# Will this change to a Trainium2 kernel pass its check?

The kernel runs 3 model parts in a row (fastc, vitl, phimoe) on the 8 cores of one Trainium2 chip. It is written with Tile and Bass and kept as a source tree under src/, which a build step joins into one file. The check builds it, runs it in the instruction-level simulator with the race detector on, and compares the outputs with a reference. The source before the change passes.

## The change

~~~diff
--- a/src/common/attend.py
+++ b/src/common/attend.py
@@ -29,7 +29,7 @@
             for k, (h, lo, hi) in enumerate(s.fills[g]):
                 f.red.wait(nc.tensor, at + k - RING + 1)
                 dst = rows[(at + k) % RING][:, 0 : hi - lo]
-                f.fill.up(nc.tensor.matmul(dst, lhsT=s.q(h, j)[0:E] if heads == 1 else s.q(h, j), rhs=s.keys(h)[:, lo:hi], start=True, stop=True))
+                f.fill.up(nc.tensor.matmul(dst, lhsT=s.raw(h, j), rhs=s.keys(h)[:, lo:hi], start=True, stop=True))
         def turn(j, what):
             f.took.wait(nc.tensor, turns["n"])
             turns["n"] += 1
@@ -55,8 +55,8 @@
             if heads == 2:
                 for (h, keys), bank in zip(group, banks):
                     base, width = s.heads[h], len(keys)
-                    rhs = shift[j % 2][base : base + 1, :].unsqueeze(1).to_broadcast([1, width, P])
-                    nc.tensor.matmul(bank[:, 0 : width * P], lhsT=kit.ones[base : base + 1, 0:P], rhs=rhs, start=True, stop=False)
+                    rhs = shift[j % 2][base : base + E, :].unsqueeze(1).to_broadcast([E, width, P])
+                    nc.tensor.matmul(bank[:, 0 : width * P], lhsT=kit.first[base : base + E, :], rhs=rhs, start=True, stop=False)
             for i in range(max(len(keys) for _, keys in group)):
                 for (h, keys), bank in zip(group, banks):
                     if i < len(keys):
@@ -71,11 +71,16 @@
                 for i in range(s.k_tiles):
                     inst = nc.tensor.matmul(out[:, h * (E + 1) : (h + 1) * (E + 1)], lhsT=prob[j % 2][:, h * s.k_tiles + i, :], rhs=s.value(h, i), start=i == 0, stop=i == s.k_tiles - 1)
             f.pv.up(inst)
-        for _ in range(s.warm):
-            nc.tensor.matmul(stack[0][:], lhsT=kit.ones[:, 0:P], rhs=kit.ones[:], start=True, stop=True)
+        def warm(n, bank):
+            for _ in range(n):
+                nc.tensor.matmul(bank, lhsT=kit.ones[:, 0:P], rhs=kit.ones[:, 0 : bank.shape[1]], start=True, stop=True)
+        warm(s.warm, stack[0][:])
         lag = {"fill": 0, "neg": 1, "put": 1, "pv": 2, "back": 3}
         steps = [(what, t - lag[what], g) for t in range(tiles + 3) for what, g in s.order if 0 <= t - lag[what] < tiles]
+        idle = {("fill", 0): 5, ("fill", 1): 3}
         for what, j, g in steps:
+            if what == "neg" and ("fill", j) in idle:
+                warm(idle["fill", j], out[:])
             {"fill": lambda: fill(j, g), "neg": lambda: turn(j, "neg"), "put": lambda: put(j, g), "pv": lambda: pv(j), "back": lambda: turn(j, "back")}[what]()
         order = [spec for group in s.fills for spec in group]
         for j in range(tiles + 2):
--- a/src/common/consts.py
+++ b/src/common/consts.py
@@ -7,6 +7,10 @@
     make_identity(nc, kit.ident[:])
     kit.ones = zone.tile("ones", [P, 512], BF)
     nc.vector.memset(kit.ones[:], 1.0)
+    kit.first = zone.tile("first", [P, P], BF)
+    nc.vector.memset(kit.first[:], 0.0)
+    for base in (0, 64):
+        nc.vector.memset(kit.first[base : base + 1, :], 1.0)
     kit.power = zone.tile("power", [P, 1], F32)
     nc.vector.memset(kit.power[:], -0.5)
 def signed_swap(kit, zone, half, name):
--- a/src/common/stream.py
+++ b/src/common/stream.py
@@ -10,16 +10,9 @@
         self.kit, self.loads = kit, loads
         self.tiles, self.next, self.released, self.finished = {}, 0, 0, set()
         self.sems = [kit.tc.alloc_semaphore(f"stream{i}") for i in range(FLIGHTS)]
-        self.go, self.copied = kit.tc.alloc_semaphore("stream_go"), kit.tc.alloc_semaphore("stream_copied")
-        self.gone, self.seen = 0, 0
-        self.scratch = kit.arena.const.tile("stream_scratch", [1, 8], BF)
+        self.arrived = None
     def arrival(self, ap):
-        nc = self.kit.nc
-        self.gone += 1
-        with self.kit.tc.tile_critical(name=f"arrival{self.gone}", done={(self.copied, 1): [self.scratch]}):
-            nc.gpsimd.tensor_copy(self.scratch[:, 0:1], ap).then_inc(self.copied, 1)
-            nc.gpsimd.wait_ge(self.copied, 1)
-            nc.gpsimd.sem_inc(self.go, 1)
+        self.arrived = ap
     def refill(self, upto=None):
         limit = min(len(self.loads), self.released + SLOTS, upto or len(self.loads))
         while self.next < limit:
@@ -31,9 +24,9 @@
         sem = self.sems[self.next % FLIGHTS]
         done = {}
         with kit.tc.tile_critical(name=f"load{self.next}", done=done):
-            if self.seen < self.gone:
-                kit.nc.sync.wait_ge(self.go, self.gone)
-                self.seen = self.gone
+            if self.arrived is not None:
+                kit.nc.sync.keepalive_nop([kit.nc.sync.lower_ap(self.arrived)])
+                self.arrived = None
             for at, shape, ap in load.pieces:
                 size = 1
                 for n in shape:
--- a/src/fastc/attn.py
+++ b/src/fastc/attn.py
@@ -16,8 +16,8 @@
     shape = Shape(
         name="fa", heads=[0], q_tiles=10, k_tiles=10, scale=0.125, order=ORDER, warm=12,
         fills=[[(0, 0, 512)], [(0, 512, 1024)], [(0, 1024, 1280)]], stacks=[[(0, range(0, 4))], [(0, range(4, 8))], [(0, range(8, 10))]],
-        q=lambda h, j: q[:, j * P : (j + 1) * P], keys=lambda h: k[0 : C.E].rearrange("p r c -> p (r c)"),
-        k=lambda h, i: k[:, i, 0:P] if i < 8 else ka[:, i - 8, :], value=lambda h, i: v[:, i, :], row=lambda j: q[C.E :, j * P : (j + 1) * P],
+        q=lambda h, j: q[:, j * P : (j + 1) * P], raw=lambda h, j: q[:, j * P : (j + 1) * P], keys=lambda h: k[:].rearrange("p r c -> p (r c)"),
+        k=lambda h, i: k[:, i, 0:P] if i < 8 else ka[:, i - 8, :], value=lambda h, i: v[:, i, :], row=lambda j: q[C.E : C.E + 1, j * P : (j + 1) * P],
         values=lambda out: out[:, 0 : C.E].unsqueeze(1), sums=lambda out: out[:, C.E :], tiles=[q, k, env.ka, v, mixed],
     )
     attend(kit, shape, zone, lambda j: mixed[:, SHIFT + j * P : SHIFT + (j + 1) * P], env.bv[:])
--- a/src/fastc/qkv.py
+++ b/src/fastc/qkv.py
@@ -39,9 +39,11 @@
         nc.scalar.copy(out=send[:], in_=v[:].rearrange("p (h e) -> p h e", e=C.E))
 def qkv(kit, env, tiles, zone, keep):
     nc, cols = kit.nc, env.cols
-    env.q, env.k = keep.tile("fq", [C.E + 1, C.T], BF), keep.tile("fk", [C.E + 1, 8, C.OWN], BF)
-    env.ka, env.v = keep.tile("fka", [C.E + 1, 2, 8, 16], BF), keep.tile("fv", [P, 10, C.E + 1], BF)
+    env.q, env.k = keep.tile("fq", [P, C.T], BF), keep.tile("fk", [P, 8, C.OWN], BF)
+    env.ka, env.v = keep.tile("fka", [P, 2, 8, 16], BF), keep.tile("fv", [P, 10, C.E + 1], BF)
     nc.gpsimd.memset(env.v[:, :, C.E : C.E + 1], 1.0)
+    for t in (env.q, env.k, env.ka):
+        nc.gpsimd.memset(t[C.E :], 0.0)
     nc.gpsimd.memset(env.k[C.E : C.E + 1, :, :], 1.0)
     nc.gpsimd.memset(env.ka[C.E : C.E + 1, :, :, :], 1.0)
     h = normed(kit, zone, NORM, [x[:] for x in tiles], C.OWNED, C.OWN, C.KC, lambda c: cols("g_a", c), lambda c: cols("b_a", c), C.EPS, "qkv", early=True)
--- a/src/vitl/attn.py
+++ b/src/vitl/attn.py
@@ -13,7 +13,7 @@
     shape = Shape(
         name="va", heads=[0, C.E], q_tiles=8, k_tiles=8, scale=0.125, order=ORDER, warm=12,
         fills=halves(0, 512) + halves(512, 1024), stacks=[[(0, range(4)), (1, range(4))], [(0, range(4, 8)), (1, range(4, 8))]],
-        q=lambda h, j: q[part(h), j, :], keys=lambda h: k[part(h)].rearrange("p r c -> p (r c)"), k=lambda h, i: k[part(h), i, :],
+        q=lambda h, j: q[part(h), j, :], raw=lambda h, j: q[part(h), j, :], keys=lambda h: k[part(h)].rearrange("p r c -> p (r c)"), k=lambda h, i: k[part(h), i, :],
         value=lambda h, i: v[:, i, 1 + 65 * h : 66 + 65 * h], row=None,
         values=lambda out: out[:, 1:129].rearrange("p (h e) -> p h e", h=2), sums=lambda out: out[:, 0:130:129], tiles=[q, k, v, mixed],
     )
~~~

## Review

The diff rewrites fills, shift matmuls and warm-up in src/common/attend.py. Which semaphores order the fill ring, the out bank and the stack banks?

~~~text
$ cat -n src/common/attend.py | sed -n '1,80p'
1	from src.common.base import BF, F32, P, Act, Alu
2	from src.common.flow import Flows
3	E = 64
4	RING = 3
5	class Shape:
6	    def __init__(self, **fields):
7	        self.__dict__.update(fields)
8	def attend(kit, s, zone, mixed, bias):
9	    tc, nc, arena, n = kit.tc, kit.nc, kit.arena, s.name
10	    heads, tiles = len(s.heads), s.q_tiles
11	    if not hasattr(kit, "attend_flows"):
12	        kit.attend_flows = Flows(kit, "at", ("fill", "red", "neg", "turn", "took", "stack", "exp", "pv", "inv", "mix"))
13	    rows, stack = (arena.banks(f"{n}_{kind}", [P, 512], F32, range(at, at + RING)) for kind, at in (("rows", 0), ("stack", 3)))
14	    out, turned = arena.bank(n + "_out", [P, heads * (E + 1)], F32, 6), arena.bank(n + "_turn", [P, P], F32, 7)
15	    fills, stacks = sum(map(len, s.fills)), sum(map(len, s.stacks))
16	    top = [zone.tile(f"{n}_top{i}", [P, fills], F32) for i in range(3)]
17	    negm = [zone.tile(f"{n}_negm{i}", [P, heads], BF) for i in range(3)]
18	    shift = [zone.tile(f"{n}_shift{i}", [P, P], BF) for i in range(2)] if heads == 2 else []
19	    prob = [zone.tile(f"{n}_prob{i}", [P, heads * s.k_tiles, P], BF) for i in range(2)]
20	    inv = [zone.tile(f"{n}_inv{i}", [P, heads], F32) for i in range(2)]
21	    mix = [zone.tile(f"{n}_mix{i}", [P, heads * E], BF) for i in range(2)]
22	    used = [*rows, *stack, out, turned, *top, *negm, *shift, *prob, *inv, *mix]
23	    done = {}
24	    with tc.tile_critical(name=n, done=done):
25	        f = kit.attend_flows.start()
26	        shifted, turns = {}, {"n": 0}
27	        def fill(j, g):
28	            at = fills * j + sum(map(len, s.fills[:g]))
29	            for k, (h, lo, hi) in enumerate(s.fills[g]):
30	                f.red.wait(nc.tensor, at + k - RING + 1)
31	                dst = rows[(at + k) % RING][:, 0 : hi - lo]
32	                f.fill.up(nc.tensor.matmul(dst, lhsT=s.q(h, j)[0:E] if heads == 1 else s.q(h, j), rhs=s.keys(h)[:, lo:hi], start=True, stop=True))
33	        def turn(j, what):
34	            f.took.wait(nc.tensor, turns["n"])
35	            turns["n"] += 1
36	            if what == "neg":
37	                f.neg.wait(nc.tensor, j + 1)
38	                shifted[j] = turns["n"]
39	                if heads == 1:
40	                    inst = nc.tensor.matmul(turned[E : E + 1, :], lhsT=negm[j % 3][:], rhs=kit.ident[:], start=True, stop=True)
41	                else:
42	                    for h, base in enumerate(s.heads):
43	                        inst = nc.tensor.matmul(turned[base : base + E, :], lhsT=negm[j % 3][:, h : h + 1].to_broadcast([P, E]), rhs=kit.ident[:], start=True, stop=True)
44	            else:
45	                f.mix.wait(nc.tensor, j + 1)
46	                inst = nc.tensor.matmul(turned[0 : heads * E, :], lhsT=mix[j % 2][:], rhs=kit.ident[:], start=True, stop=True)
47	            f.turn.up(inst)
48	        def put(j, g):
49	            at = stacks * j + sum(map(len, s.stacks[:g]))
50	            f.took.wait(nc.tensor, shifted[j])
51	            group = s.stacks[g]
52	            for k in range(len(group)):
53	                f.exp.wait(nc.tensor, at + k - RING + 1)
54	            banks = [stack[(at + k) % RING] for k in range(len(group))]
55	            if heads == 2:
56	                for (h, keys), bank in zip(group, banks):
57	                    base, width = s.heads[h], len(keys)
58	                    rhs = shift[j % 2][base : base + 1, :].unsqueeze(1).to_broadcast([1, width, P])
59	                    nc.tensor.matmul(bank[:, 0 : width * P], lhsT=kit.ones[base : base + 1, 0:P], rhs=rhs, start=True, stop=False)
60	            for i in range(max(len(keys) for _, keys in group)):
61	                for (h, keys), bank in zip(group, banks):
62	                    if i < len(keys):
63	                        last = i == len(keys) - 1
64	                        inst = nc.tensor.matmul(bank[:, i * P : (i + 1) * P], lhsT=s.k(h, keys[i]), rhs=s.q(h, j), start=heads == 1, stop=heads == 1 or last)
65	                        if last:
66	                            f.stack.up(inst)
67	        def pv(j):
68	            f.exp.wait(nc.tensor, stacks * (j + 1))
69	            f.mix.wait(nc.tensor, j)
70	            for h in range(heads):
71	                for i in range(s.k_tiles):
72	                    inst = nc.tensor.matmul(out[:, h * (E + 1) : (h + 1) * (E + 1)], lhsT=prob[j % 2][:, h * s.k_tiles + i, :], rhs=s.value(h, i), start=i == 0, stop=i == s.k_tiles - 1)
73	            f.pv.up(inst)
74	        for _ in range(s.warm):
75	            nc.tensor.matmul(stack[0][:], lhsT=kit.ones[:, 0:P], rhs=kit.ones[:], start=True, stop=True)
76	        lag = {"fill": 0, "neg": 1, "put": 1, "pv": 2, "back": 3}
77	        steps = [(what, t - lag[what], g) for t in range(tiles + 3) for what, g in s.order if 0 <= t - lag[what] < tiles]
78	        for what, j, g in steps:
79	            {"fill": lambda: fill(j, g), "neg": lambda: turn(j, "neg"), "put": lambda: put(j, g), "pv": lambda: pv(j), "back": lambda: turn(j, "back")}[what]()
80	        order = [spec for group in s.fills for spec in group]
~~~

Lines 13-14 put rows in banks 0-2, stack in 3-5, out in 6, turned in 7; line 69 holds pv(j) until the mix count reaches j. Hazards: warm matmuls on out before neg 1 against pv(0) and its reader; row E of q read by fill while the shift row is written. Which engines read out and write the rows?

~~~text
$ cat -n src/common/attend.py | sed -n '80,150p'
80	        order = [spec for group in s.fills for spec in group]
81	        for j in range(tiles + 2):
82	            if j < tiles:
83	                for k, (h, lo, hi) in enumerate(order):
84	                    at = fills * j + k
85	                    f.fill.wait(nc.vector, at + 1)
86	                    f.red.up(nc.vector.tensor_reduce(out=top[j % 3][:, k : k + 1], in_=rows[at % RING][:, 0 : hi - lo], axis=kit.X, op=Alu.max))
87	                nc.vector.wait_ge(f.red.sem, fills * (j + 1))
88	                view = top[j % 3][:].rearrange("p (a h) -> p h a", h=heads)
89	                f.neg.up(nc.vector.tensor_reduce(out=negm[j % 3][:], in_=view, axis=kit.X, op=Alu.max, negate=True))
90	            if 0 <= j - 2 < tiles:
91	                i = j - 2
92	                f.pv.wait(nc.vector, i + 1)
93	                nc.vector.reciprocal(inv[i % 2][:], s.sums(out)).then_inc(f.inv.sem, 1)
94	                f.inv.count += 1
95	                nc.vector.wait_ge(f.inv.sem, i + 1)
96	                view = mix[i % 2][:].rearrange("p (h e) -> p h e", h=heads)
97	                f.mix.up(nc.vector.tensor_tensor(out=view, in0=s.values(out), in1=inv[i % 2][:].unsqueeze(2).to_broadcast([P, heads, E]), op=Alu.mult))
98	        nc.scalar.activation(out=negm[2][0:1, 0:1], in_=kit.ones[0:1, 0:1], func=Act.Exp)
99	        turns = 0
100	        for what, j, g in steps:
101	            if what in ("neg", "back"):
102	                turns += 1
103	                f.turn.wait(nc.scalar, turns)
104	                if what == "back":
105	                    f.took.up(nc.scalar.activation(out=mixed(j), in_=turned[0 : heads * E, :], func=Act.Identity, bias=bias))
106	                elif heads == 1:
107	                    f.took.up(nc.scalar.copy(out=s.row(j), in_=turned[E : E + 1, :]))
108	                else:
109	                    f.took.up(nc.scalar.copy(out=shift[j % 2][:], in_=turned[:]))
110	            if what == "put":
111	                at = stacks * j + sum(map(len, s.stacks[:g]))
112	                f.pv.wait(nc.scalar, j - 1)
113	                for k, (h, keys) in enumerate(s.stacks[g]):
114	                    f.stack.wait(nc.scalar, at + k + 1)
115	                    w = len(keys)
116	                    first = h * s.k_tiles + keys[0]
117	                    src = stack[(at + k) % RING][:, 0 : w * P].rearrange("p (i q) -> p i q", i=w)
118	                    f.exp.up(nc.scalar.activation(out=prob[j % 2][:, first : first + w, :], in_=src, func=Act.Exp, scale=s.scale))
119	        done.update(kit.attend_flows.done("took", [*used, *s.tiles]))
~~~

The shape in the diff names ORDER, q, k, ka and row, which the previous lines of attend.py use as s.order, s.q and s.k. Does ORDER in src/fastc/attn.py place pv before neg?

~~~text
$ cat -n src/fastc/attn.py | sed -n '1,50p'
1	from concourse import bass
2	from src.common.attend import Shape, attend
3	from src.common.base import BF, F32, P, Alu
4	from src.common.exchange import scatter
5	from src.common.project import down
6	from src.fastc import config as C
7	SHIFT = 4
8	OUT = (0, 1)
9	ORDER = [("fill", 0), ("neg", 0), ("fill", 1), ("pv", 0), ("fill", 2), ("put", 0), ("put", 1), ("back", 0), ("put", 2)]
10	def attention(kit, env, tiles, zone, keep):
11	    nc, q, k, v = kit.nc, env.q, env.k, env.v
12	    mixed = keep.tile("mixed", [C.E, C.T + 2 * SHIFT], BF)
13	    nc.gpsimd.memset(mixed[:, 0:SHIFT], 0.0)
14	    nc.gpsimd.memset(mixed[:, SHIFT + C.T :], 0.0)
15	    ka = env.ka[:].rearrange("p t r i -> p t (r i)")
16	    shape = Shape(
17	        name="fa", heads=[0], q_tiles=10, k_tiles=10, scale=0.125, order=ORDER, warm=12,
18	        fills=[[(0, 0, 512)], [(0, 512, 1024)], [(0, 1024, 1280)]], stacks=[[(0, range(0, 4))], [(0, range(4, 8))], [(0, range(8, 10))]],
19	        q=lambda h, j: q[:, j * P : (j + 1) * P], keys=lambda h: k[0 : C.E].rearrange("p r c -> p (r c)"),
20	        k=lambda h, i: k[:, i, 0:P] if i < 8 else ka[:, i - 8, :], value=lambda h, i: v[:, i, :], row=lambda j: q[C.E :, j * P : (j + 1) * P],
21	        values=lambda out: out[:, 0 : C.E].unsqueeze(1), sums=lambda out: out[:, C.E :], tiles=[q, k, env.ka, v, mixed],
22	    )
23	    attend(kit, shape, zone, lambda j: mixed[:, SHIFT + j * P : SHIFT + (j + 1) * P], env.bv[:])
24	    window = keep.tile("window", [C.E, 8, C.WIN], BF)
25	    def windows(first, step, width):
26	        m = mixed[:, first : first + width]
27	        return bass.AP(m.tensor, m.offset, [list(m.ap[0]), [step, 8], [1, width]])
28	    scatter(kit, [(window[:, :, 0:136], "p R c", windows(SHIFT + 252, 128, 136), "p S c"),
29	                  (window[:, :, 136 : C.WIN], "p R c", windows(SHIFT - 4, 32, 40), "p S c")])
30	    env.stream.arrival(window[0:1, 0, 136:137])
31	    env.stream.refill()
32	    wo = env.stream.get("o")[0 : C.E, :].rearrange("p (h n) -> p h n", h=8)
33	    y0, y1 = (kit.arena.bank(f"fo_y{t}", [n, C.D], F32, OUT[t]) for t, n in enumerate((P, 96)))
34	    groups = [[(y0[:], slice(C.B0, C.B0 + P))], [(y1[0:64, :], C.T1A), (y1[64:96, :], C.T1B)]]
35	    down(kit, groups, lambda c, part: window[:, c, part], lambda c: wo[:, c, :], 8, env.rows["o"][:])
36	    env.stream.done("o")
37	    env.stream.refill()
38	    news = []
39	    for t, (x, y) in enumerate(zip(tiles, (y0, y1))):
40	        new = keep.tile(f"fo_x{t}", x.shape, F32)
41	        nc.vector.tensor_tensor(out=new[:], in0=y[:], in1=x[:], op=Alu.add)
42	        news.append(new)
43	    return news
~~~

Line 9 runs neg 1 at t=2 ahead of pv 0 in the fastc order, so the warm writes precede pv(0) there; vitl is open. New hazards: memset rows of q, k, ka against their fill, and stream loads losing the go semaphore. How does stream.py order its loads?

~~~text
$ cat -n src/common/stream.py | sed -n '1,70p'
1	from src.common.arena import SLOTS
2	from src.common.base import BF, P
3	SLOT = 4096
4	FLIGHTS = 6
5	class Load:
6	    def __init__(self, key, *pieces):
7	        self.key, self.pieces = key, pieces
8	class Stream:
9	    def __init__(self, kit, loads):
10	        self.kit, self.loads = kit, loads
11	        self.tiles, self.next, self.released, self.finished = {}, 0, 0, set()
12	        self.sems = [kit.tc.alloc_semaphore(f"stream{i}") for i in range(FLIGHTS)]
13	        self.go, self.copied = kit.tc.alloc_semaphore("stream_go"), kit.tc.alloc_semaphore("stream_copied")
14	        self.gone, self.seen = 0, 0
15	        self.scratch = kit.arena.const.tile("stream_scratch", [1, 8], BF)
16	    def arrival(self, ap):
17	        nc = self.kit.nc
18	        self.gone += 1
19	        with self.kit.tc.tile_critical(name=f"arrival{self.gone}", done={(self.copied, 1): [self.scratch]}):
20	            nc.gpsimd.tensor_copy(self.scratch[:, 0:1], ap).then_inc(self.copied, 1)
21	            nc.gpsimd.wait_ge(self.copied, 1)
22	            nc.gpsimd.sem_inc(self.go, 1)
23	    def refill(self, upto=None):
24	        limit = min(len(self.loads), self.released + SLOTS, upto or len(self.loads))
25	        while self.next < limit:
26	            self._issue()
27	    def _issue(self):
28	        kit, load = self.kit, self.loads[self.next]
29	        tile = kit.arena.ring.tile(f"w{self.next}", [P, SLOT], BF, at=self.next % SLOTS * 2 * SLOT)
30	        self.tiles[load.key] = tile
31	        sem = self.sems[self.next % FLIGHTS]
32	        done = {}
33	        with kit.tc.tile_critical(name=f"load{self.next}", done=done):
34	            if self.seen < self.gone:
35	                kit.nc.sync.wait_ge(self.go, self.gone)
36	                self.seen = self.gone
37	            for at, shape, ap in load.pieces:
38	                size = 1
39	                for n in shape:
40	                    size *= n
41	                dst = tile[0 : ap.shape[0], at : at + size]
42	                if len(shape) == 2:
43	                    dst = dst.rearrange("p (a b) -> p a b", b=shape[1])
44	                kit.nc.sync.dma_start(out=dst, in_=ap).then_inc(sem, 16)
45	            done[(sem, 16 * len(load.pieces))] = [tile]
46	        self.next += 1
47	    def get(self, key):
48	        return self.tiles[key]
49	    def done(self, *keys):
50	        self.finished.update(keys)
51	        while self.released < len(self.loads) and self.loads[self.released].key in self.finished:
52	            self.released += 1
~~~

The fastc attention calls stream.arrival at line 30 and scatter at line 28, and q, k, ka come from env. Which lines of src/ use ORDER, arrival, refill, the exchange calls, kit.first, and the tiles q, k, ka, and which file calls attention per layer?

~~~text
$ grep -rnE 'ORDER|arrival\(|refill\(|scatter\(|gather\(|env\.(q|k|ka)\b|attention\(|qkv\(|kit\.first|def exchange|alltoall' src
src/vitl/layer.py:23:    qkv(kit, env, y0, arena.left.restart(), keep)
src/vitl/layer.py:24:    env.stream.arrival(env.v[0:1, 0, 2:3])
src/vitl/layer.py:25:    env.stream.refill()
src/vitl/layer.py:29:    x = attention(kit, env, y0, arena.left.restart(), keep)
src/vitl/layer.py:34:    gather(kit, [(full[:, :].rearrange("(r p) c -> p r c", p=P), "p R c", y1[:], "p c")])
src/vitl/mlp.py:23:            stream.refill()
src/vitl/attn.py:7:ORDER = [("fill", 0), ("neg", 0), ("pv", 0), ("fill", 1), ("put", 0), ("back", 0), ("put", 1)]
src/vitl/attn.py:8:def attention(kit, env, y0, zone, keep):
src/vitl/attn.py:9:    nc, q, k, v = kit.nc, env.q, env.k, env.v
src/vitl/attn.py:14:        name="va", heads=[0, C.E], q_tiles=8, k_tiles=8, scale=0.125, order=ORDER, warm=12,
src/vitl/attn.py:22:    scatter(kit, [(mine[:], "p R c", mixed[:], "p S c")])
src/vitl/attn.py:23:    env.stream.arrival(mine[0:1, 0, 0:1])
src/vitl/attn.py:24:    env.stream.refill()
src/vitl/attn.py:32:    env.stream.refill()
src/vitl/qkv.py:18:def qkv(kit, env, y0, zone, keep):
src/vitl/qkv.py:20:    env.q, env.k, env.v = keep.tile("vq", [P, 8, P], BF), keep.tile("vk", [P, 8, P], BF), keep.tile("vv", [P, 8, SLOT], BF)
src/vitl/qkv.py:45:    scatter(kit, [(env.q[:], "p R c", sends["q"][:], "p S c"), (env.k[:], "p R c", sends["k"][:], "p S c")],
src/schedule.py:18:        stream.refill(upto=8)
src/common/stream.py:16:    def arrival(self, ap):
src/common/stream.py:23:    def refill(self, upto=None):
src/common/exchange.py:3:def scatter(kit, *sets):
src/common/exchange.py:5:def gather(kit, *sets):
src/phimoe/layer.py:34:    env.stream.refill()
src/phimoe/layer.py:38:    q, v = qkv(kit, env, h, keys, zone)
src/phimoe/finish.py:17:    gather(kit, [(every[:], "(R i) c", part[:], "i c")])
src/phimoe/qkv.py:16:    gather(kit, [(every[:], "p R k c", send[:], "p k c")])
src/phimoe/qkv.py:24:def qkv(kit, env, h, keys, zone):
src/fastc/layer.py:48:    qkv(kit, env, x, arena.left.restart(), arena.keep)
src/fastc/layer.py:49:    env.stream.refill(upto=16)
src/fastc/layer.py:54:    x = attention(kit, env, x, arena.left.restart(), arena.right)
src/fastc/layer.py:57:    env.stream.refill()
src/fastc/layer.py:64:    gather(kit, [(a, "p R c", y[1][C.A_ROWS, :], "p c"), (b, "p R c", y[0][:], "p c")])
src/fastc/attn.py:9:ORDER = [("fill", 0), ("neg", 0), ("fill", 1), ("pv", 0), ("fill", 2), ("put", 0), ("put", 1), ("back", 0), ("put", 2)]
src/fastc/attn.py:10:def attention(kit, env, tiles, zone, keep):
src/fastc/attn.py:11:    nc, q, k, v = kit.nc, env.q, env.k, env.v
src/fastc/attn.py:15:    ka = env.ka[:].rearrange("p t r i -> p t (r i)")
src/fastc/attn.py:17:        name="fa", heads=[0], q_tiles=10, k_tiles=10, scale=0.125, order=ORDER, warm=12,
src/fastc/attn.py:21:        values=lambda out: out[:, 0 : C.E].unsqueeze(1), sums=lambda out: out[:, C.E :], tiles=[q, k, env.ka, v, mixed],
src/fastc/attn.py:28:    scatter(kit, [(window[:, :, 0:136], "p R c", windows(SHIFT + 252, 128, 136), "p S c"),
src/fastc/attn.py:30:    env.stream.arrival(window[0:1, 0, 136:137])
(54 lines in all)
~~~

The fastc attention imports scatter from src/common/exchange.py. Hazard: an arrival that is now a sync-engine keepalive placed ahead of the stream loads. How is a received tile marked written?

~~~text
$ cat -n src/common/exchange.py | sed -n '1,60p'
1	from src.common.base import CORES
2	GROUP = [list(range(CORES))]
3	def scatter(kit, *sets):
4	    return _run(kit, sets, "rearrange")
5	def gather(kit, *sets):
6	    return _run(kit, sets, "repeat")
7	def _run(kit, sets, form):
8	    tc, waits = kit.tc, []
9	    with tc.collective(replica_groups=GROUP, sems=len(sets), shared_outs=[move[0] for moves in sets for move in moves]) as cc:
10	        for sem, moves in zip(cc.sems, sets):
11	            total = 0
12	            for dst, dst_dims, src, src_dims in moves:
13	                total += cc.remote_dma_broadcast_einops(dst, src, remote_sem=sem, sizes={"R": CORES, "S": CORES}, **{form: f"R {src_dims} -> S {dst_dims}"})
14	            waits.append(cc.wait_inc(sem, total, acquire=[move[0] for move in moves]))
15	    return waits
~~~

Vitl line 7 also has neg 0 and neg 1 ahead of pv 0. The collective takes destinations as shared outputs and acquires them at wait_inc. In the fastc qkv, which writers fill q, k and ka, are memsets of rows 64 on ahead of the collective, and what does the exchange write?

~~~text
$ cat -n src/fastc/qkv.py | sed -n '1,80p'
1	from src.common.base import BF, F32, P, Act, Alu
2	from src.common.exchange import scatter
3	from src.common.norm import normed
4	from src.fastc import config as C
5	NORM, QK, OTHER, V = (0, 1), (2, 3, 4), (5, 6, 7), (0, 1)
6	GROUPS = ((0, 3), (3, 3), (6, 2))
7	def interleave(kit, env, zone):
8	    w = zone.tile("w_qk", [P, C.KC, C.HEADS, 2, C.E], BF)
9	    for t in range(2):
10	        raw = env.stream.get("qk")[:, t * 2048 : (t + 1) * 2048].rearrange("p (k h e) -> p k h e", k=4, e=C.E)
11	        kit.nc.gpsimd.tensor_copy(w[:, :, :, t, :], raw)
12	    env.stream.done("qk")
13	    env.w_qk = w[:].rearrange("p k h t e -> p k h (t e)")
14	def rotated(kit, env, h, zone, send):
15	    nc, arena = kit.nc, kit.arena
16	    x, sin = zone.tile("qk_x", [P, C.HEADS, C.OWN], BF), zone.tile("qk_sin", [P, C.HEADS, C.OWN], BF)
17	    cos = zone.tile("qk_cos", [P, C.HEADS, C.OWN], BF)
18	    spread = lambda t, n: t[:].unsqueeze(1).to_broadcast([P, n, C.OWN])
19	    for i, (g, n) in enumerate(GROUPS):
20	        qk = arena.bank(f"qk_ps{g}", [P, n, C.OWN], F32, QK[i])
21	        for j in range(n):
22	            nc.tensor.matmul(qk[:, j, :], lhsT=env.row_qk[:, (g + j) * P : (g + j + 1) * P], rhs=kit.ones[0:1, 0 : C.OWN], start=True, stop=False)
23	            for k in range(C.KC):
24	                nc.tensor.matmul(qk[:, j, :], lhsT=env.w_qk[:, k, g + j, :], rhs=h[:, k, :], start=False, stop=k == C.KC - 1)
25	        part = slice(g, g + n)
26	        nc.scalar.copy(out=x[:, part, :], in_=qk[:])
27	        nc.vector.tensor_tensor(out=cos[:, part, :], in0=x[:, part, :], in1=spread(env.rotation.cos, n), op=Alu.mult)
28	        other = arena.bank(f"qk_sw{g}", [P, n, C.OWN], F32, OTHER[i])
29	        nc.tensor.matmul(other[:], lhsT=env.swap[:], rhs=x[:, part, :], start=True, stop=True)
30	        nc.vector.tensor_tensor(out=sin[:, part, :], in0=other[:], in1=spread(env.rotation.sin, n), op=Alu.mult)
31	        nc.vector.tensor_tensor(out=send[:, part, :], in0=sin[:, part, :], in1=cos[:, part, :], op=Alu.add)
32	def values(kit, env, h, sends):
33	    nc, arena = kit.nc, kit.arena
34	    wv = env.stream.get("vp")[:, 0:2048].rearrange("p (k n) -> p k n", k=4)
35	    for bank, cols_of, send in ((V[0], slice(0, P), sends[0]), (V[1], slice(P, C.OWN), sends[1])):
36	        v = arena.bank(f"v_ps{bank}", [cols_of.stop - cols_of.start, C.D], F32, bank)
37	        for k in range(C.KC):
38	            nc.tensor.matmul(v[:], lhsT=h[:, k, cols_of], rhs=wv[:, k, :], start=k == 0, stop=k == C.KC - 1)
39	        nc.scalar.copy(out=send[:], in_=v[:].rearrange("p (h e) -> p h e", e=C.E))
40	def qkv(kit, env, tiles, zone, keep):
41	    nc, cols = kit.nc, env.cols
42	    env.q, env.k = keep.tile("fq", [C.E + 1, C.T], BF), keep.tile("fk", [C.E + 1, 8, C.OWN], BF)
43	    env.ka, env.v = keep.tile("fka", [C.E + 1, 2, 8, 16], BF), keep.tile("fv", [P, 10, C.E + 1], BF)
44	    nc.gpsimd.memset(env.v[:, :, C.E : C.E + 1], 1.0)
45	    nc.gpsimd.memset(env.k[C.E : C.E + 1, :, :], 1.0)
46	    nc.gpsimd.memset(env.ka[C.E : C.E + 1, :, :, :], 1.0)
47	    h = normed(kit, zone, NORM, [x[:] for x in tiles], C.OWNED, C.OWN, C.KC, lambda c: cols("g_a", c), lambda c: cols("b_a", c), C.EPS, "qkv", early=True)
48	    qk, vb, va = zone.tile("s_qk", [P, C.HEADS, C.OWN], BF), zone.tile("s_vb", [P, C.HEADS, C.E], BF), zone.tile("s_va", [32, C.HEADS, C.E], BF)
49	    rotated(kit, env, h, zone, qk)
50	    values(kit, env, h, (vb, va))
51	    q = env.q[0 : C.E, :]
52	    first = [(q[:, 256:].rearrange("p (r c) -> p r c", c=P), "p R c", qk[0:64, :, 0:P], "p S c"),
53	             (q[:, 0:256].rearrange("p (r c) -> p r c", c=32), "p R c", qk[0:64, :, P:], "p S c"),
54	             (env.k[0 : C.E, :, :], "p R c", qk[64:P, :, :], "p S c")]
55	    then = [(env.v[:, 0:8, 0:64], "p R c", vb[:], "p S c")]
56	    for t in range(2):
57	        then.append((env.v[:, 8 + t, 0:64], "(R i) c", va[16 * t : 16 * t + 16], "i S c"))
58	    scatter(kit, first, then)
59	    a = env.k[0 : C.E, :, P:].rearrange("p r (t i) -> p t r i", t=2)
60	    for t in range(2):
61	        nc.gpsimd.tensor_copy(env.ka[0 : C.E, t, :, :], a[:, t, :, :])
62	    env.stream.arrival(env.v[0:1, 8, 0:1])
~~~

The grep showed src/fastc/layer.py calling qkv with arena.keep, attention with arena.right, and refill at lines 49 and 57. Is the ap kept in self.arrived still alive when the next load is issued?

~~~text
$ cat -n src/fastc/layer.py | sed -n '25,75p'
25	    more = columns(kit).load(const, temp, 0, [nc.gpsimd])
26	    env.rotation = Rotation(kit, const, temp, 1)
27	    for key, name in (("f2", "b_f2down"), ("o", "b_o"), ("pw2", "b_pw2"), ("pw1", "b_pw1")):
28	        env.rows[key] = load_row(kit, const, "row_" + key, ins["fastc_" + name], nc.gpsimd)
29	    env.row_qk = const.tile("row_qk", [1, 2 * C.D], BF)
30	    both = env.row_qk[:].rearrange("p (h t e) -> p h t e", t=2, e=C.E)
31	    for t, name in enumerate("qk"):
32	        nc.gpsimd.dma_start(out=both[:, :, t, :], in_=row(ins["fastc_b_" + name]).rearrange("p (h e) -> p h e", e=C.E))
33	    env.rows["g_out"], env.rows["b_out"] = (load_row(kit, temp, "row_" + n, ins["fastc_" + n], nc.gpsimd) for n in ("g_out", "b_out"))
34	    env.bv = load_column(kit, const, "fbv", ins["fastc_b_v"], nc.gpsimd)
35	    env.swap = signed_swap(kit, const, 32, "swap32")
36	    env.mask = halo_mask(kit, const)
37	    return more
38	def run(kit, env):
39	    arena = kit.arena
40	    x = ffn(kit, env, "f1", env.x, C.WINDOW, C.WIN, PARTS, arena.left, arena.keep)
41	    more = prepare(kit, env, arena.const, arena.right)
42	    interleave(kit, env, arena.right)
43	    env.cols = more.turn()
44	    env.rotation.turn()
45	    env.half_bias = arena.const.tile("half_bias", [P, C.KC], F32)
46	    at = env.cols.at["b_pw1"] + C.KC
47	    kit.nc.gpsimd.tensor_scalar(out=env.half_bias[:], in0=env.cols.tile[:, at : at + C.KC], scalar1=0.5, scalar2=None, op0=Alu.mult)
48	    qkv(kit, env, x, arena.left.restart(), arena.keep)
49	    env.stream.refill(upto=16)
50	    for n, bank in (("g_out", 4), ("b_out", 5)):
51	        setattr(env, n, arena.const.tile("f" + n, [P, C.D], BF))
52	        spread_row(kit, getattr(env, n)[:], env.rows[n], bank, n)
53	    env.diag = diagonals(kit, arena.right.restart(), env.cols)
54	    x = attention(kit, env, x, arena.left.restart(), arena.right)
55	    x = conv(kit, env, x, arena.left.restart(), arena.keep.restart())
56	    x = ffn(kit, env, "f2", x, C.OWNED, C.OWN, OWN_PARTS, arena.right.restart(), arena.keep, early=True)
57	    env.stream.refill()
58	    return final(kit, env, x, arena.left.restart(), arena.keep)
59	def publish(kit, y):
60	    nc = kit.nc
61	    full = nc.dram_tensor("y0_full", [C.T, C.D], BF)
62	    a = full[0:256, :].rearrange("(r p) c -> p r c", p=32)
63	    b = full[256:, :].rearrange("(r p) c -> p r c", p=P)
64	    gather(kit, [(a, "p R c", y[1][C.A_ROWS, :], "p c"), (b, "p R c", y[0][:], "p c")])
65	    nc.gpsimd.dma_start(out=kit.outs[0][:, :], in_=full[:, :])
~~~

Stream.refill stops at the least of released plus SLOTS, upto and the number of loads, so an arrival may stay pending. Zones come from src/common/arena.py, which stream.py imports. How large is each zone, and how is a tile placed there?

~~~text
$ grep -rnE . src/common/arena.py
1:from src.common.base import F32, P
2:KB = 1024
3:SLOTS, SLOT_BYTES = 14, 8 * KB
4:PLAN = (("const", 22 * KB), ("ring", SLOTS * SLOT_BYTES), ("keep", 14 * KB), ("left", 20 * KB), ("right", 22 * KB))
5:BANK = 2 * KB
6:SIZE = {"dt.bfloat16": 2, "dt.float32": 4}
7:class Zone:
8:    def __init__(self, pool, name, start, size):
9:        self.pool, self.name, self.start, self.size, self.used, self.most = pool, name, start, size, 0, 0
10:    def tile(self, name, shape, dtype, at=None):
11:        width = SIZE[str(dtype)]
12:        for n in shape[1:]:
13:            width *= n
14:        at = self.used if at is None else at
15:        end = at + (width + 31) // 32 * 32
16:        assert end <= self.size, f"zone {self.name}: {name} ends at {end} of {self.size}"
17:        self.used = max(self.used, end)
18:        self.most = max(self.most, self.used)
19:        return self.pool.tile(list(shape), dtype, name=name, offset=self.start + at)
20:    def restart(self, at=0):
21:        self.used = at
22:        return self
23:class Arena:
24:    def __init__(self, sbuf, psum):
25:        self.psum, self.zones, at = psum, {}, 0
26:        for name, size in PLAN:
27:            self.zones[name] = Zone(sbuf, name, at, size)
28:            at += size
29:    def __getattr__(self, name):
30:        return self.zones[name]
31:    def bank(self, name, shape, dtype, bank):
32:        return self.psum.tile(list(shape), dtype, name=name, offset=bank * BANK)
33:    def banks(self, name, shape, dtype, numbers):
34:        return [self.bank(f"{name}{i}", shape, dtype, n) for i, n in enumerate(numbers)]
~~~

Zones count bytes per partition: SLOTS is 14, and PLAN fixes offsets, so the wider partition range of q, k, ka needs no more bytes. Memsets precede the scatter of rows 0-63. Where do the libraries define keepalive_nop, lower_ap and tile_critical?

~~~text
$ grep -rnE 'def keepalive_nop|keepalive_nop|def lower_ap|def tile_critical|def wait_inc|def remote_dma_broadcast_einops|shared_outs' lib/concourse
(library or docs, not printed)
~~~

The grep pointed to tile_rust.pyi line 849 for tile_critical, and tile.py line 727 and 898 for wait_inc and a keepalive in the collective. What does a tile_critical do with tiles it reads that are absent from done?

~~~text
$ cat -n lib/concourse/tile_rust.pyi | sed -n '845,924p'
(library or docs, not printed)
~~~

The grep of src/ showed vitl/layer.py line 24 leaving env.v as an arrival just ahead of refill. Which zone holds env.v, and is it restarted before a later load can read the kept ap?

~~~text
$ cat -n src/vitl/layer.py | sed -n '8,44p'
8	from src.vitl.qkv import qkv
9	from src.vitl.weights import columns
10	def prepare(kit, stream, const, temp):
11	    nc, ins = kit.nc, kit.ins
12	    env = Env()
13	    env.stream = stream
14	    env.cols = columns(kit).load(const, temp, 7, [nc.gpsimd])
15	    env.row_o = load_row(kit, const, "v_row_o", ins["vitl_b_o"], nc.gpsimd)
16	    env.row_down = load_row(kit, const, "v_row_down", ins["vitl_b_down"], nc.gpsimd)
17	    env.bv = load_column(kit, const, "v_bv", ins["vitl_b_v"], nc.gpsimd)
18	    env.cols.turn()
19	    return env
20	def run(kit, env, y0, publish):
21	    arena = kit.arena
22	    keep = arena.right.restart()
23	    qkv(kit, env, y0, arena.left.restart(), keep)
24	    env.stream.arrival(env.v[0:1, 0, 2:3])
25	    env.stream.refill()
26	    env.b_down = arena.const.tile("v_b_down", [P, C.D], BF)
27	    spread_row(kit, env.b_down[:], env.row_down, 6, "b_down")
28	    publish()
29	    x = attention(kit, env, y0, arena.left.restart(), keep)
30	    return mlp(kit, env, x, arena.left.restart(), arena.keep)
31	def publish(kit, y1):
32	    nc = kit.nc
33	    full = nc.dram_tensor("y1_full", [C.T, C.D], BF)
34	    gather(kit, [(full[:, :].rearrange("(r p) c -> p r c", p=P), "p R c", y1[:], "p c")])
35	    nc.scalar.dma_start(out=kit.outs[1][:, :], in_=full[:, :])
36	    return full
~~~

The last lines show env.v in arena.right, which attention shares without a restart, and the next arrival at src/vitl/attn.py line 23 precedes its refill. The stub did not show how a critical releases tiles it reads. That point and the const zone total stay open; does the changed kernel pass?

## Verdict

1. The change fills with 128-row q and k in fastc, widens the shift matmul, adds warm matmuls on out, and replaces the go semaphore by a sync keepalive.
2. Out bank: attend.py line 14 gives out bank 6. The added warm runs precede neg 0 and neg 1. In both ORDER lists neg 1 (t=2) stands ahead of pv 0 (t=2) on the tensor engine; vector reads out only after pv (line 92). Closed.
3. Row 64 of q: fill j reads column block j; the scalar copy into that block waits for turn, hence neg j, hence all red counts of j (lines 87, 37, 103). The fill sees the memset zero, so k's row of ones adds nothing; the rows above 64 are zero. Closed.
4. Shift: scalar copies all 128 rows (line 109); kit.first has one row of ones per half, so the product is unchanged. Closed.
5. Memory: arena.py counts bytes per partition, so wider q, k, ka cost nothing. kit.first adds 256 bytes to const against 22 KB, and the scratch leaves; the total was not read. Open, likely fits.
6. Stream: sync formerly waited for go, raised after a gpsimd read of the arrival. Now the keepalive declares that read to Tile, likely ordered after wait_inc's acquire (exchange.py line 14). How the critical releases the arrival tile was not shown. Open, it weighs most; it likely holds, as the old gpsimd read was also absent from done.

Forecast: passes.

## The check

~~~text
tile_stack_fastc_vitl_phimoe.py: 33 modules, 1187 lines
Relative error of output 0 in the simulator: 3.741e-03
Relative error of output 1 in the simulator: 4.561e-03
Relative error of output 2 in the simulator: 5.420e-03
1 passed
~~~

## What the pass rests on

The run passed with the three outputs close to the reference. The added warm matmuls carry no wait on the reader of out, so safety there rests on their steps. If the last burst moves from neg 1 to neg 2, after pv 0, what does the check report?

The warm matmuls write the out bank without a wait, safe because neg 1 precedes pv 0 on the tensor engine. With the burst at neg 2, it follows pv 0, while vector reads out at lines 93 and 97 of the old attend.py. The tensor engine has then waited in fastc for red count 7, from tile 2, which vector raises before its mix of tile 0. Nothing orders burst and reader; the race detector should name out.

~~~diff
--- a/src/common/attend.py
+++ b/src/common/attend.py
@@ -77,7 +77,7 @@
         warm(s.warm, stack[0][:])
         lag = {"fill": 0, "neg": 1, "put": 1, "pv": 2, "back": 3}
         steps = [(what, t - lag[what], g) for t in range(tiles + 3) for what, g in s.order if 0 <= t - lag[what] < tiles]
-        idle = {("fill", 0): 5, ("fill", 1): 3}
+        idle = {("fill", 0): 5, ("fill", 2): 3}
         for what, j, g in steps:
             if what == "neg" and ("fill", j) in idle:
                 warm(idle["fill", j], out[:])
~~~

Likely a data race: RaceCondition in the simulator on fa_out, between a warm matmul on the tensor engine ahead of neg 2 and the vector reciprocal or tensor_tensor of tile 0 that reads out.

~~~text
tile_stack_fastc_vitl_phimoe.py: 33 modules, 1187 lines
E   concourse.bass_interp.WorkerRaceCondition: Worker process crashed during simulation: 1 (exit code 1), 2 (exit code 1), 3 (exit code 1), 4 (exit code 1), 5 (exit code 1), 6 (exit code 1), 7 (exit code 1), 8 (exit code 1)
E   Worker 1 raised bass_rust.PsumBankConflict: PSUM bank conflict (core 0): DVE READ(fa_out_725) and the earlier PE WRITE(fa_out_725) both use PSUM bank 6, partitions 0-31, and nothing orders them: the earlier instruction is PE instruction #538 and engine DVE is only synchronized with PE instructions through #524. Two engines may not access one 2048-byte PSUM bank within the same 32-partition quadrant at the same time, reads included and whether or not their bytes overlap (here partitions 0-127 on PE and 0-127 on DVE): the bank is one single-ported RAM per partition and the hardware does not arbitrate. On trn2 the NEFF runs to completion and NRT reports TRAINIUM_NC_ERROR_TYPE_PSUM_COLLISION (NRT_EXEC_COMPLETED_WITH_ERR, code 1004), a colliding read can return corrupted data and a colliding Activation or DVE write is mostly dropped; measured for every pairing of a PE write, an Activation read or write and a DVE read or write in one block, clean across quadrants and across banks. Order the two with a semaphore wait, or put them on different banks. (neuron-cc's scheduler fences such pa
E   Prior Instruction I-814 :  PE Matmult out=[dt.float32@fa_out_725_set:[[65, 128], [1, 65]]] in=[dt.bfloat16@ones_114_set:[[512, 128], [1, 65]], dt.bfloat16@ones_114_set:[[512, 128], [1, 128]]] start_tensor_calc=True stop_tensor_calc=True tile_size=(128, 128) tile_position=(0, 0)  layer=timed_kernel
E   Current Instruction I-1112 : DVE Reciprocal wait:S[DVE_88]>=42 out=[dt.float32@fa_inv0_735_set:[[1, 128], [1, 1]]] in=[dt.float32@fa_out_725_set+64:[[65, 128], [1, 1]]]  update:S[at_inv]++1 layer=timed_kernel
E   Prior WRITE AP: PhysicalAccessPattern(ap=[[65, 128], [1, 65]], offset=0, dtype=dt.float32, dynamic_ap_info=None, memref='fa_out_725', memsetref='fa_out_725_set', shape_register=None, bass_ap=None)
E   Current READ AP: PhysicalAccessPattern(ap=[[65, 128], [1, 1]], offset=64, dtype=dt.float32, dynamic_ap_info=None, memref='fa_out_725', memsetref='fa_out_725_set', shape_register=None, bass_ap=None)
E   Prior Instruction Traceback:
E     File "test_sim_stack_fastc_vitl_phimoe.py", line 1161, in test_tile_stack_fastc_vitl_phimoe
E       _rtest()
E     File "test_sim_stack_fastc_vitl_phimoe.py", line 867, in test_tile_stack_fastc_vitl_phimoe
E       _ret = tile_stack_fastc_vitl_phimoe_kernel(tc, ins, outs)
E     File "src/main.py:16, in tile_stack_fastc_vitl_phimoe_kernel
E       schedule__run(tc, ins, outs)
E     File "src/schedule.py:19, in schedule__run
E       y0 = fastc_layer__run(kit, env)
E     File "src/fastc/layer.py:54, in fastc_layer__run
E       x = fastc_attn__attention(kit, env, x, arena.left.restart(), arena.right)
E     File "src/fastc/attn.py:23, in fastc_attn__attention
E       common_attend__attend(kit, shape, zone, lambda j: mixed[:, fastc_attn__SHIFT + j * common_base__P : fastc_attn__SHIFT + (j + 1) * common_base__P], env.bv[:])
E     File "src/common/attend.py:83, in common_attend__attend
E       warm(idle["fill", j], out[:])
E     File "src/common/attend.py:76, in warm
E       nc.tensor.matmul(bank, lhsT=kit.ones[:, 0:common_base__P], rhs=kit.ones[:, 0 : bank.shape[1]], start=True, stop=True)
E   Current Instruction Traceback:
E     File "test_sim_stack_fastc_vitl_phimoe.py", line 1161, in test_tile_stack_fastc_vitl_phimoe
E       _rtest()
E     File "test_sim_stack_fastc_vitl_phimoe.py", line 867, in test_tile_stack_fastc_vitl_phimoe
E       _ret = tile_stack_fastc_vitl_phimoe_kernel(tc, ins, outs)
E     File "src/main.py:16, in tile_stack_fastc_vitl_phimoe_kernel
E       schedule__run(tc, ins, outs)
E     File "src/schedule.py:19, in schedule__run
E       y0 = fastc_layer__run(kit, env)
E     File "src/fastc/layer.py:54, in fastc_layer__run
E       x = fastc_attn__attention(kit, env, x, arena.left.restart(), arena.right)
E     File "src/fastc/attn.py:23, in fastc_attn__attention
E       common_attend__attend(kit, shape, zone, lambda j: mixed[:, fastc_attn__SHIFT + j * common_base__P : fastc_attn__SHIFT + (j + 1) * common_base__P], env.bv[:])
E     File "src/common/attend.py:98, in common_attend__attend
E       nc.vector.reciprocal(inv[i % 2][:], s.sums(out)).then_inc(f.inv.sem, 1)
E   (The other workers' errors are in this exception's `raised`, and on stderr.)
1 failed
~~~

## Why

In src/common/attend.py the added warm matmuls write the tile out, PSUM bank 6, with no wait on its vector reader. Both ORDER lists put neg ahead of pv, with lags 1 and 2, so the bursts at neg 0 and neg 1 stand ahead of pv 0 on the tensor engine, and vector waits for f.pv before reading out. Moving the second burst to neg 2, after pv 0, failed as a PsumBankConflict on fa_out between a warm matmul and the vector reciprocal. The runs do not isolate the keepalive in src/common/stream.py, the zeroed rows or kit.first. In these runs, warm matmuls without a wait held where they stood ahead of attend's own first matmul into their bank, and the burst placed after pv 0 failed.

Read before the verdict: src/common/attend.py:1-80, src/common/attend.py:80-150, src/fastc/attn.py:1-50, src/common/stream.py:1-70, src/common/exchange.py:1-60, src/fastc/qkv.py:1-80, src/fastc/layer.py:25-75, lib/concourse/tile_rust.pyi:845-924, src/vitl/layer.py:8-44.
